# Will this change to a Trainium2 kernel pass its check?

The kernel runs 3 model parts in a row (pythia1b, helium, granmoe) on the 8 cores of one Trainium2 chip. It is written with Tile and Bass and kept as a source tree under src/, which a build step joins into one file. The check builds it, runs it in the instruction-level simulator with the race detector on, and compares the outputs with a reference. The source before the change passes.

## The change

~~~diff
--- a/src/granmoe/keys.py
+++ b/src/granmoe/keys.py
@@ -15,9 +15,10 @@
     s.frees(there, p.kt)
     return there
 def pad(k, s):
-    t = k.gr.keys[2]
-    there = k.dve.up(k.nc.vector.memset(t[64:128], 0.0))
-    s.frees(there, t)
+    p, memset = k.gr, k.nc.vector.memset
+    k.dve.up(memset(p.v[:, -64:], 0.0))
+    there = k.dve.up(memset(p.keys[2][64:128], 0.0))
+    s.frees(there, p.keys[2], p.v)
     return there
 def pairs(k, s, which):
     return [pair(k, s, i) for i in which]
--- a/src/granmoe/output.py
+++ b/src/granmoe/output.py
@@ -4,10 +4,9 @@
 from src.granmoe.config import K, RESIDUAL, ROWS
 def zeros(k, s):
     p, memset = k.gr, k.nc.vector.memset
-    k.dve.up(memset(p.v[:, -64:], 0.0))
     k.dve.up(memset(p.vn[:, 64:], 0.0))
     k.mark["qb0"] = k.dve.up(memset(p.qb[:], 0.0))
-    s.frees(k.mark["qb0"], p.qb, p.v, p.vn)
+    s.frees(k.mark["qb0"], p.qb, p.vn)
 def project(k, s, there):
     nc, p = k.nc, k.gr
     bank = k.banks.next(s)
--- a/src/schedule.py
+++ b/src/schedule.py
@@ -105,7 +105,7 @@
         gains += helium_norm.gains(k, s, 1)
         total = helium_norm.squares(k, s, 1, total)
         wait(nc.sync, keys.pad(k, s))
-        k.stream.run(s, granmoe_load.keys(k) + granmoe_load.projections(k) + granmoe_load.values(k), 2)
+        k.stream.run(s, granmoe_load.keys(k) + granmoe_load.projections(k) + granmoe_load.values(k), 4)
         roots = []
         between = {i: (lambda _, j=j: early_tile(k, s, j)) for j, i in enumerate((5, 6, 7, 8, 11, 12))}
         between[9] = lambda _: roots.append(helium_norm.root(k, s, total))
~~~

## Review

The change moves the zeroing of p.v's last 64 columns from output.zeros to keys.pad, and raises the last argument of one stream.run from 2 to 4. This look asks what src/schedule.py places around line 105, before and after it.

~~~text
$ cat -n src/schedule.py | sed -n '60,139p'
60	        project.turn_values(k, s)
61	        for one in rest:
62	            scores.divide(k, s, *one)
63	        late.steps(2)
64	        mix.turn(k, s, LATE)
65	        late.steps(2)
66	        mix.values(k, s, LATE)
67	        late.steps(1)
68	        mix.turn(k, s, EARLY)
69	        late.steps(1)
70	        mix.values(k, s, EARLY)
71	        late.finish()
72	        s.frees(k.mark["scores"], p.q, p.k)
73	    with Section(k) as s:
74	        tables.residual(k, s)
75	        rotation.spread(k, s)
76	    rotation.emit(k)
77	    granmoe_mix.halves(k)
78	    with Section(k) as s:
79	        down.grid(k, s, LATE, EVEN)
80	    k.x.scatter_parts(p.recv[LATE][0][:], p.part[LATE][0][:])
81	    with Section(k) as s:
82	        down.tiles(k, s, LATE, ODD)
83	    k.x.scatter_parts(p.recv[LATE][1][:], p.part[LATE][1][:])
84	def late_exchange(k):
85	    p = k.py
86	    with Section(k) as s:
87	        up.tiles(k, s, EARLY, (0,))
88	        wait(k.nc.vector, k.mark["hid", EARLY, 0])
89	        fold.tile_on_dve(k, s, LATE, 0)
90	        up.tiles(k, s, EARLY, (1, 2))
91	        up.tiles(k, s, EARLY, (3, 4, 5, 6))
92	        fold.tile(k, s, LATE, 1)
93	    for j in range(2):
94	        k.x.gather_tiles(p.y[j][:], p.own[LATE][j][:])
95	def helium(k):
96	    nc, p = k.nc, k.py
97	    with Section(k) as s:
98	        *product, done = up.product(k, s, EARLY, 7)
99	        gains = helium_norm.gains(k, s, 0)
100	        up.finish(k, s, EARLY, 7, *product, done)
101	        odd_weights(k, s, gains[0], done)
102	        nc.scalar.preload_act_table(ACT.Sqrt)
103	        wait(nc.scalar, done)
104	        total = helium_norm.squares(k, s, 0)
105	        gains += helium_norm.gains(k, s, 1)
106	        total = helium_norm.squares(k, s, 1, total)
107	        wait(nc.sync, keys.pad(k, s))
108	        k.stream.run(s, granmoe_load.keys(k) + granmoe_load.projections(k) + granmoe_load.values(k), 2)
109	        roots = []
110	        between = {i: (lambda _, j=j: early_tile(k, s, j)) for j, i in enumerate((5, 6, 7, 8, 11, 12))}
111	        between[9] = lambda _: roots.append(helium_norm.root(k, s, total))
112	        between[10] = lambda _: rows.turn(k, s, p.own[LATE], (0, 1), p.rows[LATE], p.rows[LATE][:, :, 0])
113	        made = gate.products(k, s, gains, between)
114	        gate.finish(k, s, made, roots[0])
115	    rows.send(k, p.late_rows, p.rows[LATE])
116	    with Section(k) as s:
117	        down.tiles(k, s, EARLY, EVEN[6:])
118	    k.x.scatter_parts(p.recv[EARLY][0][:], p.part[EARLY][0][:])
119	    with Section(k) as s:
120	        down.tiles(k, s, EARLY, ODD[:2])
121	        helium_down.tiles(k, s, range(8))
122	    k.x.scatter_parts(k.he.recv[0][:], k.he.part[0][:])
123	    with Section(k) as s:
124	        helium_down.tiles(k, s, range(8, 16))
125	        output.zeros(k, s)
126	def early_tile(k, s, j):
127	    wait(k.nc.tensor, k.mark["hid", EARLY, 7])
128	    down.tiles(k, s, EARLY, EVEN[j:j + 1], k.nc.scalar)
129	def odd_weights(k, s, here, up_done):
130	    wait(k.nc.sync, here)
131	    marks = k.stream.run(s, helium_load.gate_up(k, 1))
132	    for half in range(2):
133	        k.mark["weights", 8 + 4 * half] = marks[2 * half:2 * half + 2]
134	    wait(k.nc.sync, up_done)
135	    k.stream.run(s, helium_load.down(k) + granmoe_load.output(k))
136	def granmoe(k):
137	    p, he, out = k.py, k.he, k.outs
138	    with Section(k) as s:
139	        down.tiles(k, s, EARLY, ODD[2:3])
~~~

Those lines show keys.pad inside the section of helium opened at line 97, with nc.sync waiting on its return before stream.run, and output.zeros at line 125 later. This look asks where stream.run, its last parameter and its classes are defined and called in src.

~~~text
$ grep -rnE 'stream|class .*:|def run' src
src/schedule.py:16:def run(tc, ins, outs):
src/schedule.py:37:        k.stream.batch(s, k.small[5], load.angles(k) + granmoe_load.angles(k), k.nc.scalar)
src/schedule.py:38:        k.stream.batch(s, k.small[0], k.vectors[0].loads(), k.nc.sync)
src/schedule.py:39:        k.stream.batch(s, k.small[1], k.vectors[1].loads(), k.nc.sync)
src/schedule.py:45:        for name, marks in zip(("w_k", "w_q", "w_v"), (k.stream.run(s, w) for w in load.projections(k))):
src/schedule.py:48:        k.stream.run(s, load.weights(k))
src/schedule.py:54:        k.stream.run(s, helium_load.gate_up(k, 0, range(4)))
src/schedule.py:55:        k.stream.run(s, helium_load.gate_up(k, 0, range(4, 8), 1), 2)
src/schedule.py:108:        k.stream.run(s, granmoe_load.keys(k) + granmoe_load.projections(k) + granmoe_load.values(k), 2)
src/schedule.py:131:    marks = k.stream.run(s, helium_load.gate_up(k, 1))
src/schedule.py:135:    k.stream.run(s, helium_load.down(k) + granmoe_load.output(k))
src/common/arena.py:15:class Arena:
src/common/banks.py:2:class Bank:
src/common/banks.py:8:class Banks:
src/common/stream.py:3:class Stream:
src/common/stream.py:20:    def run(self, s, loads, depth=LANES):
src/common/order.py:1:class Count:
src/common/order.py:25:class Section:
src/common/vectors.py:6:class Vectors:
src/common/matmul.py:10:class Grid:
src/common/exchange.py:6:class Exchange:
src/common/kernel.py:5:from src.common.stream import Stream
src/common/kernel.py:6:class Kernel:
src/common/kernel.py:12:        self.stream = Stream(self)
src/common/kernel.py:14:        self.counts = [self.pe, self.act, self.dve, self.pool, *self.small, *self.stream.lanes]
src/pythia1b/plan.py:3:class Plan:
src/pythia1b/up.py:12:class Late:
src/pythia1b/load.py:7:        k.mark["x", i] = k.stream.batch(s, k.small[2 + i], [(p.x[i], p.x[i][:], x[i * P:(i + 1) * P, :])], k.nc.scalar)
src/granmoe/plan.py:3:class Plan:
src/build.py:43:class Module:
src/helium/plan.py:3:class Plan:
~~~

The schedule lines leave open where p.v, p.vn and p.qb are placed. This look asks which lines of src name the Granmoe tiles v, vn, qb and keys, as writers, readers or allocations.

~~~text
$ grep -rnE '\b(gr|p)\.(v|vn|qb|keys|kt)\b|\b(v|vn|qb|keys)\b *=|"(v|vn|qb|keys)"' src
src/schedule.py:193:    tensors = [*gr.keys, gr.v, gr.w_q, gr.w_kv, gr.w_o, gr.angle_row, k.vectors[1].rows, *p.recv[EARLY], *he.recv, gr.y1, *he.rows, *p.first_rows]
src/common/setup.py:26:    v = k.vectors[0] if name in k.vectors[0].first else k.vectors[1]
src/common/setup.py:30:    v = k.vectors[0] if name in k.vectors[0].first else k.vectors[1]
src/pythia1b/mix.py:26:        pairs = [(p.v[0:n, j, m * P:(m + 1) * P], p.pt[half][0:n, j, :]) for j, n in key_tiles(half)]
src/pythia1b/mix.py:31:    s.frees(done, p.v, p.pt[half])
src/pythia1b/norm.py:38:                cols = k.vectors[0].cols[:, at:at + 2 * K].rearrange("p (v c) -> p c v", v=2)
src/pythia1b/project.py:44:    there = evacuate.copy(k, nc.vector, bank, done, p.v[:].rearrange("p i e -> p (i e)"), bank.b[:, 0:6 * P])
src/pythia1b/project.py:46:    s.frees(there, p.v)
src/pythia1b/project.py:54:    keys = products(k, s, "w_k", (0, 1), ready)
src/pythia1b/plan.py:38:        self.v = a("att", 8448, "v", [P, 3, 256], BF, (2, 4))
src/pythia1b/scores.py:6:    keys = 192 if i < 2 else 384
src/granmoe/mix.py:34:            nc.tensor.matmul(bank.f[:, 8 * i:8 * i + 4 * n], lhsT=p.v[:, at:at + P], rhs=p.pt[:, o:o + n, 4 * i:4 * i + 4], start=i + o == 0, stop=False, skip_group_check=True)
src/granmoe/mix.py:36:    done = k.pe.up(nc.tensor.matmul(out, lhsT=p.vn[:], rhs=p.fresh[:].rearrange("b (i n) -> b i n", n=4), start=False, stop=True, skip_group_check=True))
src/granmoe/mix.py:46:    s.frees(done, p.pt, p.v, p.fresh, p.vn)
src/granmoe/output.py:7:    k.dve.up(memset(p.v[:, -64:], 0.0))
src/granmoe/output.py:8:    k.dve.up(memset(p.vn[:, 64:], 0.0))
src/granmoe/output.py:9:    k.mark["qb0"] = k.dve.up(memset(p.qb[:], 0.0))
src/granmoe/output.py:10:    s.frees(k.mark["qb0"], p.qb, p.v, p.vn)
src/granmoe/project.py:27:    vbank.free = k.act.up(nc.scalar.copy(out=p.vn[:, 0:64], in_=vbank.b[0:ROWS, 0:64]))
src/granmoe/project.py:34:        count.up(copy(out=p.qb[r].rearrange("p (b c) -> p b c", c=52)[:, :, 2 * d:2 * d + 2], in_=src))
src/granmoe/project.py:36:        marks.append(count.up(copy(out=p.kt[r, :, 320], in_=src)))
src/granmoe/project.py:37:        s.frees(marks[-1], p.qb, p.kt)
src/granmoe/project.py:41:    s.frees(vbank.free, p.vn)
src/granmoe/plan.py:14:        self.keys = [a("hm", 3072 * j, f"g_keys{j}", [P, 24, 64], BF, (8, 9)) for j in range(3)]
src/granmoe/plan.py:15:        self.v = a("att", 5376, "g_v", [P, 64 * (PAIRS * RUN + 1)], BF, (5, 10))
src/granmoe/plan.py:23:        self.qb = a("early", 15680, "g_qb", [P, PAIRS * 52], BF, (10, 10))
src/granmoe/plan.py:24:        self.vn = a("early", 21152, "g_vn", [ROWS, P], BF, (10, 10))
src/granmoe/scores.py:11:        inst = nc.tensor.matmul(out, lhsT=p.qb[:, 48 * i:48 * i + 48], rhs=p.kt[:, i, :], start=i == 0, stop=i == PAIRS - 1)
src/granmoe/scores.py:17:    s.frees(done, p.qb, p.kt)
src/granmoe/load.py:15:    return [(k.gr.keys[j], k.gr.keys[j][0:n], src[:, 0, P * j:P * j + n, :].rearrange("b p e -> p b e")) for j, n in TILES]
src/granmoe/load.py:17:    t = k.gr.v
src/granmoe/keys.py:10:        src = p.keys[j][:, 2 * i:2 * i + 2, :].rearrange("p b e -> p (b e)")
src/granmoe/keys.py:13:    there = evacuate.copy(k, nc.scalar if i % 2 else nc.vector, bank, done, p.kt[:, i, 0:320], bank.f[:, 0:320])
src/granmoe/keys.py:14:    s.frees(done, *p.keys)
src/granmoe/keys.py:15:    s.frees(there, p.kt)
src/granmoe/keys.py:18:    t = k.gr.keys[2]
~~~

The first list put Stream at src/common/stream.py line 3 with run(s, loads, depth=LANES) at line 20, and the second put g_v in area att at offset 5376. This look asks how run uses depth for lanes and waits.

~~~text
$ cat -n src/common/stream.py | sed -n '1,60p'
1	from src.common.order import Count, wait
2	LANES = 8
3	class Stream:
4	    def __init__(self, k):
5	        self.nc = k.nc
6	        self.lanes = [Count(k.tc, f"lane{i}") for i in range(LANES)]
7	        self.marks = []
8	    def load(self, s, tensor, dst, src, depth=LANES):
9	        queue = self.nc.sync
10	        wait(queue, *(self.marks[-n] for n in {depth, LANES} if n <= len(self.marks)))
11	        mark = self.lanes[len(self.marks) % LANES].up(queue.dma_start(out=dst, in_=src), by=16)
12	        self.marks.append(mark)
13	        s.frees(mark, tensor)
14	        return mark
15	    def batch(self, s, count, loads, queue):
16	        for _, dst, src in loads:
17	            mark = count.up(queue.dma_start(out=dst, in_=src), by=16)
18	        s.frees(mark, *(tensor for tensor, _, _ in loads))
19	        return mark
20	    def run(self, s, loads, depth=LANES):
21	        return [self.load(s, tensor, dst, src, depth) for tensor, dst, src in loads]
~~~

The stream lines show sync waiting on marks[-depth] and marks[-8]. The grep showed granmoe/load.py line 15 loading keys and line 17 taking k.gr.v, but not its columns. This look asks which columns the loads write and in what order the pieces come.

~~~text
$ cat -n src/granmoe/load.py | sed -n '1,60p'
1	from src.common.names import P
2	from src.granmoe.config import PAIRS, RUN, TILES
3	def tiles(ap):
4	    return ap.rearrange("(k p) n -> p k n", p=P)
5	def angles(k):
6	    t = k.gr.angle_row
7	    return [(t, t[:, 32 * i:32 * i + 32], k.ins[name][0:1, :]) for i, name in enumerate(("granmoe_cos", "granmoe_sin"))]
8	def projections(k):
9	    p = k.gr
10	    return [(p.w_q, p.w_q[:], tiles(k.ins["granmoe_w_q"][:, :])),
11	            (p.w_kv, p.w_kv[:, :, 0:64], tiles(k.ins["granmoe_w_k"][:, :])),
12	            (p.w_kv, p.w_kv[:, :, 64:128], tiles(k.ins["granmoe_w_v"][:, :]))]
13	def keys(k):
14	    src = k.ins["granmoe_k_past"]
15	    return [(k.gr.keys[j], k.gr.keys[j][0:n], src[:, 0, P * j:P * j + n, :].rearrange("b p e -> p b e")) for j, n in TILES]
16	def values(k):
17	    t = k.gr.v
18	    src = k.ins["granmoe_v_past"][:, 0, :, :].rearrange("(i d) (q r) e -> (d q) i (r e)", d=2, r=RUN)
19	    dst = t[:, 0:PAIRS * RUN * 64].rearrange("p (i n) -> p i n", i=PAIRS)
20	    return [(t, dst[:, i:i + 3], src[:, i:i + 3]) for i in range(0, PAIRS, 3)]
21	def output(k):
22	    return [(k.gr.w_o, k.gr.w_o[:], k.ins["granmoe_w_o"][:, :])]
~~~

The grep placed Count at line 1 and Section at line 25 of src/common/order.py. This look asks what up, wait, Section and frees do, since the change gives p.v to frees in another section.

~~~text
$ cat -n src/common/order.py | sed -n '1,70p'
1	class Count:
2	    def __init__(self, tc, name):
3	        self.name, self.sem = name, tc.alloc_semaphore(name)
4	        self.n = 0
5	        self.entry = 0
6	        self.seen = {}
7	    def up(self, inst, after=None, by=1):
8	        if after is not None and after[1] > after[0].entry:
9	            inst.wait_op(after[0].sem, after[1] - after[0].entry, "sem-ge")
10	        inst.then_inc(self.sem, by)
11	        self.n += by
12	        return self, self.n
13	def flat(marks):
14	    for mark in marks:
15	        if isinstance(mark, list):
16	            yield from flat(mark)
17	        elif mark is not None:
18	            yield mark
19	def wait(engine, *marks):
20	    for mark in flat(marks):
21	        count, value = mark
22	        if value > count.entry and value > count.seen.get(engine, 0):
23	            engine.wait_ge(count.sem, value - count.entry)
24	            count.seen[engine] = value
25	class Section:
26	    def __init__(self, k):
27	        self.k, self.done, self.last, self.constants = k, {}, {}, {}
28	    def __enter__(self):
29	        for count in self.k.counts:
30	            count.entry = count.n
31	            count.seen = {}
32	        self.guard = self.k.tc.tile_critical(done=self.done)
33	        self.guard.__enter__()
34	        self.banks = {}
35	        self.k.section = self
36	        return self
37	    def frees(self, mark, *tensors):
38	        count, value = mark
39	        assert value > count.entry, "a mark from before this section"
40	        for t in tensors:
41	            before = self.last.get((t.name, count.name))
42	            self.last[t.name, count.name] = (count, max(value, before[1] if before else 0), t)
43	    def __exit__(self, *exc):
44	        if exc[0] is None:
45	            for bank in self.banks.values():
46	                for mark in flat([bank.free]):
47	                    if mark[1] > mark[0].entry:
48	                        self.frees(mark, bank.tensor)
49	            for count, value, t in self.last.values():
50	                self.done.setdefault((count.sem, value - count.entry), []).append(t[:])
51	            for count in self.k.counts:
52	                if count.n > count.entry:
53	                    self.done.setdefault((count.sem, count.n - count.entry), [])
54	            if self.done:
55	                self.done[next(iter(self.done))].extend(t[:] for t in self.constants.values())
56	            self.k.section = None
57	        return self.guard.__exit__(*exc)
~~~

Hazards named: g_v's last 64 columns over an att tile still live at line 107; stream depth 4 losing a wait for lanes, queue or space; pad's mark for keys[2] and p.v; removal of zeroing before granmoe/mix.py line 34. Load pieces stop before the last 64 columns. This look asks what else is placed in att, hm or tail.

~~~text
$ grep -rnE '\b(a|place)\("(att|hm|tail)"' src
src/pythia1b/plan.py:12:        self.hm = a("hm", 0, "hm", [P, K, ROWS + 2], BF, (1, 6))
src/pythia1b/plan.py:16:        self.stats = a("att", 14208, "stats", [P, 2, 4, 6], F32, (1, 2))
src/pythia1b/plan.py:17:        self.sums = a("att", 14400, "sums", [P, 2], F32, (1, 2))
src/pythia1b/plan.py:18:        self.junk = a("att", 5376, "junk", [P, 2048], BF, (1, 1))
src/pythia1b/plan.py:19:        self.mv = a("att", 14496, "mv", [P, 2, 3], F32, (1, 2))
src/pythia1b/plan.py:20:        self.var = a("att", 14528, "var", [P, 2, 2], F32, (1, 2))
src/pythia1b/plan.py:21:        self.split = a("att", 14560, "split", [P, 2, 2, 3], BF, (1, 2))
src/pythia1b/plan.py:30:        self.xc = a("att", 2304, "xc", [P, 3, 256], BF, (1, 6))
src/pythia1b/plan.py:31:        self.angle_rows = a("att", 1536, "angle_rows", [Q, 2, P], BF, (0, 1))
src/pythia1b/plan.py:33:        self.xct = a("att", 0, "xct", [P, 2, ROWS], BF, (0, 11))
src/pythia1b/plan.py:34:        self.cos = a("att", 3840, "cos", [64, ROWS], BF, (0, 2))
src/pythia1b/plan.py:35:        self.sin = a("att", 4608, "sin", [64, ROWS], BF, (0, 2))
src/pythia1b/plan.py:36:        self.k = a("att", 5376, "k", [P, 2, ROWS], BF, (2, 4))
src/pythia1b/plan.py:37:        self.q = a("att", 6912, "q", [P, 2, ROWS], BF, (2, 4))
src/pythia1b/plan.py:38:        self.v = a("att", 8448, "v", [P, 3, 256], BF, (2, 4))
src/pythia1b/plan.py:40:        self.turn = a("att", 9984, "turn", [64, 2, ROWS], F32, (2, 2))
src/pythia1b/plan.py:41:        self.p = [a("att", 9984 + 768 * i, f"p{i}", [Q, ROWS], BF, (3, 4)) for i in range(4)]
src/pythia1b/plan.py:42:        self.pt = [a("att", 3840, "pt_early", [P, 2, HALF], BF, (4, 4)), a("att", 13056, "pt_late", [P, 3, HALF], BF, (4, 4))]
src/pythia1b/plan.py:43:        self.mix = [a("att", 1536, "mix_early", [P, 2, HALF], BF, (4, 10)), a("att", 4608, "mix_late", [P, 2, HALF], BF, (4, 5))]
src/granmoe/plan.py:6:        self.w_q = a("tail", 0, "g_w_q", [P, K, P], BF, (0, 10))
src/granmoe/plan.py:7:        self.w_kv = a("tail", 2048, "g_w_kv", [P, K, P], BF, (0, 10))
src/granmoe/plan.py:8:        self.rot = a("tail", 4096, "g_rot", [P, 3, P], BF, (0, 10))
src/granmoe/plan.py:11:        self.angles = a("tail", 4864, "g_angles", [P, 64], BF, (5, 6))
src/granmoe/plan.py:12:        self.angle_row = a("tail", 4992, "g_angle_row", [1, 64], BF, (0, 6))
src/granmoe/plan.py:14:        self.keys = [a("hm", 3072 * j, f"g_keys{j}", [P, 24, 64], BF, (8, 9)) for j in range(3)]
src/granmoe/plan.py:15:        self.v = a("att", 5376, "g_v", [P, 64 * (PAIRS * RUN + 1)], BF, (5, 10))
src/helium/plan.py:13:        self.sq = [a("hm", 9216 + 1536 * i, f"sq{i}", [P, 4, ROWS], BF, (8, 8)) for i in range(2)]
~~~

The stream list showed Stream.lanes passing 8 counts to the kernel and depth choosing a second mark. This look asks what granmoe/config.py gives for PAIRS, RUN and TILES, which size g_v and the key loads.

~~~text
$ grep -rnE = src/granmoe/config.py
1:ROWS, K = 24, 8
2:PAIRS = 12
3:OLD, KEYS = 320, 321
4:TILES = [(0, 128), (1, 128), (2, 64)]
5:RUN = 5
6:EPS = 1e-6
7:SCALE = 0.125
8:RESIDUAL = 0.22
~~~

With PAIRS 12 and RUN 5, g_v is 7808 bytes, att 5376 to 13184; its last columns start at 13056, where pt_late (4, 4) lies. This look asks what granmoe/mix.py reads of p.v at line 34, and which waits stand ahead of it.

~~~text
$ cat -n src/granmoe/mix.py | sed -n '1,60p'
1	from src.common.names import ALU, P
2	from src.common.order import wait
3	from src.granmoe.config import OLD, PAIRS, ROWS, RUN
4	N = 2 * ROWS
5	def halves(k):
6	    t = k.gr.halves
7	    k.nc.gpsimd.memset(t[:], 0.0)
8	    for d in range(2):
9	        k.nc.gpsimd.memset(t[64 * d:64 * d + 64].rearrange("p (i d g) -> p i d g", d=2, g=2)[:, :, d], 1.0)
10	def turn(k, s, there):
11	    nc, p = k.nc, k.gr
12	    bank = k.banks.next(s)
13	    wait(nc.tensor, bank.free, there)
14	    for r in range(RUN):
15	        nc.tensor.matmul(bank.f[:, N * r:N * (r + 1)], lhsT=p.p[:, r:2 * OLD:RUN], rhs=p.diagonal[:], start=True, stop=True)
16	    at = N * RUN
17	    done = k.pe.up(nc.tensor.matmul(bank.f[0:ROWS, at:at + N], lhsT=p.p[:, 2 * OLD:].to_broadcast([N, ROWS]), rhs=p.diagonal[:], start=True, stop=True))
18	    wait(nc.vector, done)
19	    mask = p.halves[:].unsqueeze(1).to_broadcast([P, RUN, N])
20	    k.dve.up(nc.vector.tensor_tensor(out=p.pt[:], in0=bank.f[:, 0:at].rearrange("p (r n) -> p r n", n=N), in1=mask, op=ALU.mult))
21	    own = k.use(k.ident)[0:ROWS, 0:ROWS].unsqueeze(2).to_broadcast([ROWS, ROWS, 2])
22	    pair = lambda t: t.rearrange("b (c g) -> b c g", g=2)
23	    bank.free = there = k.dve.up(nc.vector.tensor_tensor(out=pair(p.fresh[:]), in0=pair(bank.f[0:ROWS, at:at + N]), in1=own, op=ALU.mult))
24	    s.frees(done, p.p, p.diagonal)
25	    s.frees(there, p.pt, p.fresh, p.halves)
26	    return there
27	def values(k, s, there):
28	    nc, p = k.nc, k.gr
29	    bank = k.banks.next(s)
30	    wait(nc.tensor, bank.free, there)
31	    for i in range(PAIRS):
32	        for o in range(0, RUN, 2):
33	            n, at = min(2, RUN - o), 64 * (RUN * i + o)
34	            nc.tensor.matmul(bank.f[:, 8 * i:8 * i + 4 * n], lhsT=p.v[:, at:at + P], rhs=p.pt[:, o:o + n, 4 * i:4 * i + 4], start=i + o == 0, stop=False, skip_group_check=True)
35	    out = bank.f[:, 0:8 * PAIRS].rearrange("e (i o n) -> e i o n", o=2, n=4)[:, :, 0]
36	    done = k.pe.up(nc.tensor.matmul(out, lhsT=p.vn[:], rhs=p.fresh[:].rearrange("b (i n) -> b i n", n=4), start=False, stop=True, skip_group_check=True))
37	    marks = []
38	    for o, (engine, copy, count) in enumerate(((nc.vector, nc.vector.tensor_copy, k.dve), (nc.scalar, nc.scalar.copy, k.act))):
39	        wait(engine, done)
40	        for g in range(2):
41	            src = bank.f[64 * o:64 * o + 64, 0:8 * PAIRS].rearrange("e (i o d g) -> e i o d g", o=2, d=2, g=2)[:, :, o, :, g]
42	            there = count.up(copy(out=p.mix[64 * g:64 * g + 64, o].rearrange("e (i d) -> e i d", d=2), in_=src))
43	        marks.append(there)
44	        s.frees(there, p.mix)
45	    bank.free = marks
46	    s.frees(done, p.pt, p.v, p.fresh, p.vn)
47	    return marks
~~~

mix.values reads p.v from column at to at+128, so its last read takes the zeroed columns. The order.py lines hand done to tc.tile_critical at each Section without showing its rule. This look asks where docs explain sections, entry waits and done.

~~~text
$ grep -rnE 'tile_critical|done=' docs
(library or docs, not printed)
~~~

The search pointed to docs/trainium-docs/programming-models/02-tile.md lines 118 to 160 for sections. This look asks what entry waits, finished values and unlisted accesses mean there.

~~~text
$ cat -n docs/trainium-docs/programming-models/02-tile.md | sed -n '116,166p'
(library or docs, not printed)
~~~

For a section with done=, those lines state that Tile orders a body instruction behind prior accesses, from before the section, to the tensors it touches, that tensors put on shared bytes by alloc_sbuf_tensor_at under different names are ordered at the edges of a body, and that the body's own increments of a listed semaphore are held back until the section before has reached its count. The grep of the tiles showed pythia1b/mix.py line 26, where pt_late is read over the bytes of g_v's last columns, and line 31, where it is given to frees. This look asks where pt_late is written and freed, and by which engines and marks.

~~~text
$ cat -n src/pythia1b/mix.py | sed -n '1,45p'
1	from src.common import evacuate, matmul, transpose
2	from src.common.names import P
3	from src.pythia1b.config import HALF, HEAD_TILES, LATE, Q, key_tiles
4	def turn(k, s, half):
5	    nc, p = k.nc, k.py
6	    bank = k.banks.next(s)
7	    pairs = []
8	    for h in range(2):
9	        for j, n in key_tiles(half):
10	            at = (3 * h + j) * Q
11	            pairs.append((bank.b[0:n, at:at + Q], p.p[2 * half + h][:, P * j:P * j + n]))
12	    done = transpose.into(k, bank, pairs, Q, k.mark["p", 2 * half], k.mark["p", 2 * half + 1])
13	    src = bank.b[:, 0:6 * Q].rearrange("p (h j q) -> p j h q", h=2, j=3)
14	    dst = p.pt[half][:].rearrange("p j (h q) -> p j h q", h=2)
15	    if half == LATE:
16	        there = evacuate.copy(k, nc.vector, bank, done, dst, src)
17	    else:
18	        for j, n in key_tiles(half):
19	            there = evacuate.copy(k, nc.vector, bank, done, dst[0:n, j], src[0:n, j])
20	    s.frees(done, p.p[2 * half], p.p[2 * half + 1])
21	    k.mark["pt", half] = there
22	def values(k, s, half):
23	    nc, p = k.nc, k.py
24	    for m in range(HEAD_TILES):
25	        bank = k.banks.next(s)
26	        pairs = [(p.v[0:n, j, m * P:(m + 1) * P], p.pt[half][0:n, j, :]) for j, n in key_tiles(half)]
27	        done = matmul.group(k, bank, bank.f[:, 0:HALF], pairs, k.mark["pt", half], k.mark["values"])
28	        there = evacuate.copy(k, nc.scalar, bank, done, p.mix[half][:, m, :], bank.f[:, 0:HALF])
29	    k.mark["mix", half] = there
30	    s.frees(there, p.mix[half])
31	    s.frees(done, p.v, p.pt[half])
~~~

pt_late's last reader carries a PE mark listed with p.pt and p.v. No opened hazard fires on the printed lines; a bound on queued DMAs was not shown. The open question is whether the changed kernel passes.

## Verdict

1. The change zeroes g_v's last 64 columns in keys.pad instead of output.zeros and runs the line 108 loads at depth 4 instead of 2.
2. Memory: those columns are att bytes 13056 to 13184 (5376 + 7680, + 128). pt_late (4, 4) lay there; its PE reads end in the section closed at line 72, listed with p.pt, and Tile orders aliases placed under different names, such as pt_late and g_v, at section edges.
3. The value loads fill columns 0 to 3840, apart from the memset. wait(nc.sync, keys.pad) still takes the later DVE mark, ahead of the loads.
4. Lanes: stream.load still waits for marks[-8], so a lane's earlier load completes before reuse. Depth 4 loosens the throttling: nc.sync waits for marks[-4] where it waited for marks[-2]; each tensor is listed for its lane's mark, and run's return is unused at line 108.
5. Reader: mix.values reads p.v in a later section; frees lists p.v under the DVE and lane counts, so Tile waits for both. qb0 still marks the last memset of zeros.
6. The risk that weighs most is four DMAs queued on sync. The other calls of stream.run, except line 55 at depth 2, use the default depth 8, so it likely holds; it remains open but weak.

Forecast: passes.

## The check

~~~text
tile_stack_pythia1b_helium_granmoe.py: 49 modules, 1621 lines
Relative error of output 0 in the simulator: 3.685e-03
Relative error of output 1 in the simulator: 4.546e-03
Relative error of output 2 in the simulator: 4.597e-03
1 passed
~~~

## What the pass rests on

The check passed, so the forecast held, and the open doubt about queued loads did not fire. Depth 4 rests on a separate lane semaphore for each load in flight, src/common/stream.py line 11. This look asks where the library defines SemaphoreRace and what raises it.

~~~text
$ grep -rnE SemaphoreRace lib/concourse
(library or docs, not printed)
~~~

This look asks what the docs say about semaphore races and about two increments in flight on one semaphore.

~~~text
$ grep -rnE '(?i)semaphore ?race|race detector' docs
(library or docs, not printed)
~~~

The search gave lib/concourse/race_detector.pyi line 42, where SemaphoreRace is a subclass of RaceCondition with no body; the docs did not show when it fires. This look asks what the stub says of increments, waits and their order.

~~~text
$ cat -n lib/concourse/race_detector.pyi | sed -n '1,80p'
(library or docs, not printed)
~~~

The stub shows SemaphoreRace as a subclass of RaceCondition and does not say what raises it. The DMA page describes early increments of a later load filling the count of an earlier one on a shared semaphore. The question for this run is whether the check reports that when the depth 4 loads share two lanes.

src/common/stream.py line 11 gives successive loads 8 lanes, so the four loads that depth 4 keeps in flight increment four different semaphores, and a wait for the load four back is met by that load. The patch gives the depth 4 run two lanes and leaves its waits alone. Loads i-4 and i-2 then share a lane while both are in flight, so the wait of nc.sync for load i-4 can be met by increments of load i-2. Depth 2 would have kept such loads apart.

~~~diff
--- a/src/common/stream.py
+++ b/src/common/stream.py
@@ -8,7 +8,7 @@
     def load(self, s, tensor, dst, src, depth=LANES):
         queue = self.nc.sync
         wait(queue, *(self.marks[-n] for n in {depth, LANES} if n <= len(self.marks)))
-        mark = self.lanes[len(self.marks) % LANES].up(queue.dma_start(out=dst, in_=src), by=16)
+        mark = self.lanes[len(self.marks) % (2 if depth == 4 else LANES)].up(queue.dma_start(out=dst, in_=src), by=16)
         self.marks.append(mark)
         s.frees(mark, tensor)
         return mark
~~~

The build likely succeeds and the run stops with SemaphoreRace from the race detector, on a wait of the SP queue for lane0 or lane1 that increments of two loads in flight can meet.

~~~text
tile_stack_pythia1b_helium_granmoe.py: 49 modules, 1621 lines
E   concourse.bass_interp.WorkerRaceCondition: Worker process crashed during simulation: 1 (exit code 1), 2 (exit code 1), 3 (exit code 1), 4 (exit code 1), 5 (exit code 1), 6 (exit code 1), 7 (exit code 1), 8 (exit code 1)
E   Worker 1 raised bass_rust.SemaphoreRace: SP (I-1707) waits for semaphore $105 lane0 >= 96, which can be met by SP (I-1696) (incremented it to 96) and also by SP (I-1702) (incremented it to 112): on hardware the wait may pass after either.
E   (The other workers' errors are in this exception's `raised`, and on stderr.)
1 failed
~~~

## Why

In src/common/stream.py, load takes lanes in rotation from eight semaphores, and nc.sync waits for the load eight back, the previous one on the same lane. At depth 4 it also waits for the load four back, which is on another lane than the load two back. The check passed so. When the try gave the depth 4 run two lanes and left its waits alone, the race detector raised SemaphoreRace: SP's wait for lane0 >= 96 could be met by the increment to 96 and by the one to 112. The runs do not isolate the moved memset of p.v, which keys.pad now lists in frees under its DVE mark.

To carry away: within a section, these loads held where nc.sync waited for a lane's previous load before starting the lane's next one, and failed where the next one started without that wait.

Read before the verdict: src/schedule.py:60-139, src/common/stream.py:1-60, src/granmoe/load.py:1-60, src/common/order.py:1-70, src/granmoe/mix.py:1-60, docs/trainium-docs/programming-models/02-tile.md:116-166, src/pythia1b/mix.py:1-45.
